# Will this change to a Trainium2 kernel pass its check?

The kernel runs 3 model parts in a row (nemotron, olmoe, olmo) on the 8 cores of one Trainium2 chip. It is written with Tile and Bass and kept as a source tree under src/, which a build step joins into one file. The check builds it, runs it in the instruction-level simulator with the race detector on, and compares the outputs with a reference. The source before the change passes.

## The change

~~~diff
--- a/src/nemotron/stages.py
+++ b/src/nemotron/stages.py
@@ -40,7 +40,7 @@
     center_rows(L)
     keep_warm(L, 2)
     L.wu = {}
-    L.stream.load("first", k_q_v(L) + up_proj(L, 0, 0, 2) + out_proj(L))
+    L.stream.load("first", k_q_v(L) + up_proj(L, 0, 0, 2) + up_proj(L, 0, 2, 4) + out_proj(L))
 def attend(L):
     transposed(L)
     double_trig(L)
@@ -56,14 +56,14 @@
         L.stream.load("late", late_vectors(L))
         attention(L, lambda h, mix: L.xchg.gather([(L.mix_all[h][:], mix[:])]))
 def project_and_share(L):
-    loads = up_proj(L, 0, 2, 4) + up_proj(L, 0, 4, 6) + up_proj(L, 0, 6, 7)
-    L.stream.load("second", loads, L.xchg.sends_to(L.mix_all[1]))
+    loads = up_proj(L, 0, 4, 6) + up_proj(L, 0, 6, 8) + up_proj(L, 1, 0, 1)
+    L.stream.load("second", loads, L.xchg.sends_to(L.mix_all[0]))
     gains2(L)
     project_out(L)
     clear_own(L)
     with L.block("x2"):
         last = send_x2(L)
-    cuts = [(0, 7, 8)] + [(n, r, r + 2) for n in (1, 2) for r in range(0, CORES, 2)]
+    cuts = [(1, 1, 2)] + [(n, r, r + 2) for n in (1, 2) for r in range(0, CORES, 2)][1:]
     loads = [up_proj(L, *cut) for cut in cuts] + [down_proj(L, g) for g in range(3)]
     L.stream.load("third", sum(loads, []), [last])
 def widen(L):
~~~

## Review

The change moves weight loads between the "first", "second" and "third" groups in src/nemotron/stages.py and changes the send that gates "second". What do lines 1-80 of that file show about the order of these loads and their readers?

~~~text
$ cat -n src/nemotron/stages.py | sed -n '1,80p'
1	from src.common.hw import CORES, LN_EXP
2	from src.common.layer import Layer
3	from src.common.matmul import keep_warm
4	from src.common.rows import TO_OWNER
5	from src.nemotron.attention import attention
6	from src.nemotron.config import GROUP, KT, TB, XC
7	from src.nemotron.constants import (
8	    copy_own_columns, double_trig, make_constants, make_late_constants, make_selections, make_token_identity,
9	    ones_under,
10	)
11	from src.nemotron.ffn import Down, up
12	from src.nemotron.finish import (
13	    clear_own, own_columns, own_residual, own_selectors, own_stats, sum_taken,
14	)
15	from src.nemotron.loads import down_proj, inputs, k_q_v, late_vectors, out_proj, up_proj, vectors
16	from src.nemotron.norms import (
17	    center_rows, gains2, norm1_stats, norm2_rows, norm2_stats, norm2_sums, rope_columns, scale2, stats, transposed,
18	)
19	from src.nemotron.oproj import project_out, send_x2
20	from src.nemotron.plan import PLAN
21	from src.nemotron.qkv import project_k
22	def open_layer(program):
23	    return Layer(program, "nemotron", 0, PLAN)
24	def start(L):
25	    constants = L.program.constants
26	    constants.make_first()
27	    loads = inputs(L)
28	    gain, bias, angles = vectors(L)
29	    L.stream.load("x", loads, beside=(L.program.semaphore("ones"), lambda: ones_under(L), L.x))
30	    L.stream.load_small("gain", gain, lane="side_gain")
31	    L.stream.load_small("bias", bias, lane="side_bias")
32	    L.stream.load_small("angles", angles)
33	    L.nc.scalar.preload_act_table_set(LN_EXP)
34	    L.program.read_core_index()
35	    constants.make_identity()
36	    make_token_identity(L)
37	    make_constants(L)
38	    constants.make_float()
39	    keep_warm(L, 18)
40	    center_rows(L)
41	    keep_warm(L, 2)
42	    L.wu = {}
43	    L.stream.load("first", k_q_v(L) + up_proj(L, 0, 0, 2) + out_proj(L))
44	def attend(L):
45	    transposed(L)
46	    double_trig(L)
47	    project_k(L, 0, XC)
48	    stats(L)
49	    rope_columns(L)
50	    project_k(L, XC, KT)
51	    make_late_constants(L)
52	    copy_own_columns(L)
53	    norm1_stats(L)
54	    make_selections(L)
55	    with L.block("mix", counted=False):
56	        L.stream.load("late", late_vectors(L))
57	        attention(L, lambda h, mix: L.xchg.gather([(L.mix_all[h][:], mix[:])]))
58	def project_and_share(L):
59	    loads = up_proj(L, 0, 2, 4) + up_proj(L, 0, 4, 6) + up_proj(L, 0, 6, 7)
60	    L.stream.load("second", loads, L.xchg.sends_to(L.mix_all[1]))
61	    gains2(L)
62	    project_out(L)
63	    clear_own(L)
64	    with L.block("x2"):
65	        last = send_x2(L)
66	    cuts = [(0, 7, 8)] + [(n, r, r + 2) for n in (1, 2) for r in range(0, CORES, 2)]
67	    loads = [up_proj(L, *cut) for cut in cuts] + [down_proj(L, g) for g in range(3)]
68	    L.stream.load("third", sum(loads, []), [last])
69	def widen(L):
70	    keep_warm(L, 12, "warm_up")
71	    scale2(L, 0)
72	    up(L, {
73	        4: lambda: scale2(L, 1), 6: lambda: own_columns(L, 0), 8: lambda: own_columns(L, 1),
74	        12: lambda: scale2(L, 2), 14: lambda: own_columns(L, 2), 16: lambda: norm2_sums(L),
75	        17: lambda: norm2_stats(L), 18: lambda: own_stats(L), 20: lambda: norm2_rows(L), 21: lambda: own_selectors(L),
76	    })
77	def narrow(L, x, meanwhile):
78	    down = L.down = Down(L)
79	    for g in range(2):
80	        down.block_a(g)
~~~

The lines show these three groups: "first" at line 43, "second" at line 60 after mix_all[1] sends, "third" at line 68 after the instruction that send_x2 returns. What do up_proj, out_proj and down_proj in src/nemotron/loads.py allocate, and does up_proj fix a tile by its first row cut?

~~~text
$ cat -n src/nemotron/loads.py | sed -n '1,80p'
1	from src.common.hw import BF16, CORES, F32
2	from src.common.stream import Load, LONG
3	from src.nemotron.config import D, DOWN_CUTS, FF, HEADS, KT, ROT, T, TH, TQ, XB, XC
4	def in_blocks(w):
5	    return w.rearrange("(b p c) f -> p b c f", b=XB, p=128)
6	def inputs(L):
7	    L.x = L.placed_all([TH + 1, 2, D // XB], BF16, "x", XB)
8	    x = L.ins["x"].rearrange("(a p) (b f) -> b p a f", p=TH, b=XB)
9	    return [Load(L.x[b], x[b], out=L.x[b][0:TH], piece=None) for b in range(XB)]
10	def vectors(L):
11	    ins = L.ins
12	    L.wd = [
13	        [L.w_down.tile([128, hi - lo, 1024], BF16, f"wd{g}{lo}") for lo, hi in zip(cuts, cuts[1:])]
14	        for g, cuts in enumerate(DOWN_CUTS)
15	    ]
16	    L.b_row = L.wd[2][0][:].rearrange("b i f -> b (i f)")[:, 0 : D // XB]
17	    L.trig = L.wd[2][1][0 : 2 * TQ, 0, 0 : T // TQ * ROT].rearrange("p (s f) -> p s f", f=ROT)
18	    L.trig2 = L.wd[2][1][0 : 2 * TQ, 1, 0 : T // TQ * ROT * 2].rearrange("p (s k f) -> p s k f", k=2, f=ROT)
19	    L.junk = L.wd[1][2][0:TH, 0, :]
20	    L.nc.vector.memset(L.b_row.bitcast(F32), 0.0)
21	    L.g1 = L.small.tile([128, KT], BF16, "g1")
22	    g1 = L.g1[:].rearrange("p (b c) -> p b c", b=XB)
23	    return [
24	        Load(L.g1, ins["g_a"][:].rearrange("(b p c) -> p b c", b=XB, p=128), out=g1)
25	    ], [
26	        Load(L.wd[2][0], ins["b_a"][:].rearrange("(b f) -> b f", b=XB), out=L.b_row[0:XB])
27	    ], [
28	        Load(L.wd[2][1], ins[name].rearrange("(q s) f -> q s f", q=TQ), out=L.trig[i * TQ : (i + 1) * TQ])
29	        for i, name in enumerate(("cos", "sin"))
30	    ]
31	def late_vectors(L):
32	    L.gb2_rows = L.small.tile([KT, 2, 128], BF16, "gb2_rows")
33	    return [
34	        Load(L.gb2_rows, L.ins[name][:].rearrange("(k p) -> k p", p=128), out=L.gb2_rows[:, i, :])
35	        for i, name in enumerate(("g_m", "b_m"))
36	    ]
37	def k_q_v(L):
38	    L.wk = L.placed_all([128, XC, 128], BF16, "wk", XB)
39	    L.wq = L.placed_all([128, 4, 384], BF16, "wq", KT // 4)
40	    L.wv = L.placed_all([128, XC, 128], BF16, "wv", XB)
41	    wk, wq, wv = (in_blocks(L.ins[name]) for name in ("w_k", "w_q", "w_v"))
42	    cuts = [divmod(4 * k, XC) for k in range(KT // 4)]
43	    return (
44	        [Load(L.wk[b], wk[:, b], piece=LONG) for b in range(XB)]
45	        + [Load(L.wq[k], wq[:, b, c : c + 4], piece=LONG) for k, (b, c) in enumerate(cuts)]
46	        + [Load(L.wv[b], wv[:, b], piece=LONG) for b in range(XB)]
47	    )
48	def out_proj(L):
49	    L.wo = L.placed_all([128, CORES, 384], BF16, "wo", HEADS)
50	    wo = L.ins["w_o"].rearrange("(r h p) f -> h p r f", r=8, h=3)
51	    return [Load(L.wo[h], wo[h]) for h in range(HEADS)]
52	def up_proj(L, n, lo, hi):
53	    wu = L.ins["w_up"].rearrange("(r n p) f -> n p r f", r=8, n=3)
54	    tile = L.w_up.tile([128, hi - lo, FF // CORES], BF16, f"wu{n}_{lo}")
55	    for r in range(lo, hi):
56	        L.wu[n, r] = tile[:, r - lo]
57	    return [Load(tile, wu[n][:, lo:hi])]
58	def down_proj(L, g):
59	    wd = L.ins["w_down"].rearrange("(i p) f -> p i f", p=128)
60	    cuts = DOWN_CUTS[g]
61	    return [
62	        Load(L.wd[g][k], wd[:, lo:hi, g * 1024 : (g + 1) * 1024]) for k, (lo, hi) in enumerate(zip(cuts, cuts[1:]))
63	    ]
~~~

loads.py line 54 names a tile wu{n}_{lo}, so the change makes wu0_6 two rows, which takes in the row of wu0_7, and splits the two-row wu1_0 into wu1_0 and wu1_1 with one row each. Which offsets does src/nemotron/plan.py give these names and their pool?

~~~text
$ cat -n src/nemotron/plan.py | sed -n '1,80p'
1	from src.common.arena import PAGES, Plan, SBUF_BYTES, STRIP_A
2	from src.common.exchange import Shared
3	from src.common.hw import BF16, CORES, KIB
4	from src.nemotron.config import GROUP, HEADS, NO, T, TA
5	WORK = PAGES[12]
6	SMALL = PAGES[19]
7	_WORK = {
8	    "x0": 0, "x1": 6144, "u": 12288, "wk0": 22272, "wk1": 25344, "wv0": 28416, "wv1": 31488,
9	    "wq": 34560, "wo": 52992,
10	    "mix_all0": 0, "mix_all1": 3072, "mix_all2": 6144,
11	    "x2_all0": 12288, "x2_all1": 15360, "x2_all2": 18432, "part": 21504, "h2": 22272,
12	    "rows2": 36864, "x2_own": 40320, "relu0": 50304, "relu1": 51072, "relu2": 51840,
13	    "part_a": 52992, "part_a2": 57088, "part_b": 59136, "parts_a": 62208, "parts_a2": 40704, "parts_b": 42752,
14	    "resid": 0, "rows_a": 6144, "sel_b": 20992,
15	}
16	_WORK |= {f"hid{f}": 46848 + 384 * f for f in range(9)}
17	_WORK |= {f"wq{k}": _WORK["wq"] + 3072 * k for k in range(6)}
18	_WORK |= {f"wo{h}": _WORK["wo"] + 6144 * h for h in range(3)}
19	BANKS = {
20	    "b_a": (7,), "c_row": (6,), "xt": range(6), "tabs": (3,), "rstd": (3,), "rep1": (0,),
21	    "kk": (7,), "z": (5, 6, 4), "zv": (2,), "kr": (2,), "vp": (3,),
22	    "gr_k": (1,), "gr_q": (7,), "gr_v": (3,), "gr_up": (3,),
23	    "s": (1, 0, 7), "pt": (1, 0, 7), "o": (5, 6, 3),
24	    "cb": (4,), "gb2": (3,), "x2_ps": (3, 4, 6), "sums": (5,), "tot": (7,), "c_own": (3,),
25	    "rep2": (4,),
26	    "up": (0, 1, 2, 5, 6),
27	    "down_a0": (3, 4), "down_a1": (7, 0), "down_a2": (3, 4), "down_b": (1, 3, 7),
28	    "resid": (2, 5, 6), "rows_a": (2, 5, 6, 0), "rows_rest": (3, 4),
29	    "warm": (7,), "warm_x": (6,), "warm_heads": (2,), "warm_up": (6,),
30	}
31	PLAN = Plan(
32	    places={name: WORK + at for name, at in _WORK.items()} | {"rows_rest": STRIP_A},
33	    areas={
34	        "w_down": (PAGES[0], 54 * KIB),
35	        "w_up": (PAGES[6], 54 * KIB),
36	        "small": (SMALL, SBUF_BYTES - SMALL),
37	    },
38	    banks=BANKS,
39	    warm="warm",
40	    blocks={
41	        "mix": (HEADS, {"mix_all": Shared([128, CORES, T], BF16, HEADS)}),
42	        "x2": (NO + 1, {"x2_all": Shared([128, CORES, T], BF16, NO), "part": Shared([2 * CORES, 2, T], BF16)}),
43	        "sum": (4, {"parts_a": Shared([TA, 2 * GROUP], BF16)}),
44	    },
45	)
~~~

Line 60 of stages.py hands the sends of mix_all to the loader as its third argument, and loads.py line 2 points to src/common/stream.py. How does Stream.load apply its after argument, and on which queue and semaphores do the loads go?

~~~text
$ cat -n src/common/stream.py | sed -n '1,80p'
1	from collections import namedtuple
2	from src.common.order import wait_for
3	LANES = 10
4	SHORT = 2304
5	LONG = 4096
6	Load = namedtuple("Load", "tile src out piece", defaults=(None, SHORT))
7	def by_partition(w, rows):
8	    return w.rearrange("(p k) c -> p k c", k=rows)
9	class Stream:
10	    def __init__(self, tc):
11	        self.tc, self.nc = tc, tc.nc
12	        self.lanes = [tc.alloc_semaphore(f"lane{k}") for k in range(LANES)]
13	        self.side = {}
14	        self.issued = 0
15	        self.last = {}
16	    def load(self, name, loads, after=(), beside=None):
17	        done, count = {}, {}
18	        with self.tc.tile_critical(name=f"load_{name}", done=done) as section:
19	            for one in loads:
20	                k = self.issued % LANES
21	                self.issued += 1
22	                before = count.get(k, 0)
23	                if k in self.last:
24	                    self.nc.sync.wait_ge(self.lanes[k], before)
25	                self._start(self.nc.sync, one, self.lanes[k])
26	                count[k] = before + 16
27	                done[self.lanes[k], count[k]] = [one.tile]
28	                self.last[k] = one.tile
29	            if beside is not None:
30	                sem, trace, tiles = beside
31	                for inst in trace():
32	                    inst.then_inc(sem, 1)
33	                done[sem, len(tiles)] = tiles
34	        for one in after:
35	            wait_for(self.tc, section, one)
36	    def load_small(self, name, loads, lane="side"):
37	        if lane not in self.side:
38	            self.side[lane] = self.tc.alloc_semaphore(lane)
39	        sem = self.side[lane]
40	        done = {(sem, 16 * len(loads)): [one.tile for one in loads]}
41	        with self.tc.tile_critical(name=f"side_{name}", done=done):
42	            self.nc.scalar.wait_ge(sem, 0)
43	            for one in loads:
44	                self._start(self.nc.scalar, one, sem)
45	    def load_now(self, out, src):
46	        self.nc.scalar.dma_start(out=out, in_=src)
47	    @staticmethod
48	    def _start(engine, one, sem):
49	        kw = {} if one.piece is None else {"max_dma_last_dim": one.piece}
50	        out = one.tile[:] if one.out is None else one.out
51	        engine.dma_start(out=out, in_=one.src, **kw).then_inc(sem, 16)
~~~

stages.py line 60 calls sends_to, and plan.py line 2 points to src/common/exchange.py. Which instructions does sends_to return, and how do gather and its semaphores order the sends and receives?

~~~text
$ cat -n src/common/exchange.py | sed -n '1,80p'
1	from collections import namedtuple
2	from contextlib import contextmanager
3	import concourse.bass as bass
4	from src.common.hw import ALL, CORES
5	from src.common.order import drop_waits
6	from src.common.routes import arms, dst_on, EVERY_ENGINE, FAR_ENGINES, mask_between, port_rows, PORTS, route
7	Shared = namedtuple("Shared", "shape dtype count clear", defaults=(None, False))
8	Piece = namedtuple("Piece", "place src whole ranks first", defaults=(0,))
9	class Exchange:
10	    def __init__(self, tc, arena):
11	        self.tc, self.arena = tc, arena
12	        self.sends = {}
13	        self.cc = None
14	        self.free = []
15	        self.ends, self.sources = None, []
16	    @contextmanager
17	    def block(self, name, outs, sems, counted=True, dram=()):
18	        with self.tc.collective(
19	            replica_groups=ALL, sems=sems + counted, shared_outs=[t[:] for t in outs] + list(dram), stream=name
20	        ) as self.cc:
21	            self.arena.pin(outs)
22	            self.free = list(self.cc.sems)
23	            self.ends, self.sources = self.free.pop() if counted else None, []
24	            yield self
25	            if self.sources:
26	                total = len(self.sources) * self.tc.nc.gpsimd.remote_dma_broadcast_local_sem_inc
27	                self.cc.wait_inc(self.ends, total, acquire_for_writing=self.sources, block_collective=True)
28	            self.arena.unpin(outs)
29	        assert not self.free, f"{name}: {len(self.free)} semaphores too many"
30	    def take(self):
31	        return self.free.pop(0)
32	    def gather(self, pairs, pattern="R p t -> S p R t", whole=None):
33	        return self._broadcast(pairs, whole, repeat=pattern)
34	    def stack(self, dst, src):
35	        rest = "a f" if len(src.shape) == 3 else "f"
36	        return self.gather([(dst, src)], f"R p {rest} -> S (R p) {rest}")
37	    def scatter(self, pairs, pattern="R p S t -> S p R t"):
38	        return self._broadcast(pairs, None, rearrange=pattern)
39	    @contextmanager
40	    def not_counted(self):
41	        ends, self.ends = self.ends, None
42	        yield
43	        self.ends = ends
44	    def _broadcast(self, pairs, whole, **pattern):
45	        sem = self.take()
46	        total = sum(self._send_all(dst, src, sem, **pattern) for dst, src in pairs)
47	        self.cc.wait_inc(sem, total, acquire=[dst for dst, _ in pairs] if whole is None else whole)
48	        return self.cc.last_trigger
49	    def _send_all(self, dst, src, sem, **pattern):
50	        inc = self.cc.remote_dma_broadcast_einops(dst, src, remote_sem=sem, local_sem=self.ends, **pattern)
51	        self.sends.setdefault(dst.tensor.name, []).append(self.cc.last_trigger)
52	        if self.ends is not None:
53	            self.sources.append(src)
54	        return inc
55	    def received(self, inst, tile):
56	        return drop_waits(self.tc, inst, self.sends_to(tile), "the receive semaphore covers the send to oneself")
57	    def sends_to(self, tile):
58	        return self.sends[tile[:].tensor.name]
59	    def collect(self, pieces, engines=EVERY_ENGINE):
60	        sems = [self.take() for _ in pieces]
61	        for arm, me in arms(self.tc):
62	            for one, sem in zip(pieces, sems):
63	                if me in one.ranks:
64	                    pnc, rid, mask = route(arm, 0)
65	                    self.cc.remote_dma(
66	                        one.place(me)[one.first :], one.src[one.first :], remote_sem=sem, pid=pnc, routing_id=rid,
67	                        dma_engine_mask=mask & engines,
68	                    )
69	            if me == 0:
70	                for one, sem in zip(pieces, sems):
71	                    total = sum((mask_between(arm, r, 0) & engines).bit_count() for r in one.ranks)
72	                    self.cc.wait_inc(sem, total, acquire=one.whole)
73	    def pairs(self, dst, src, apart, whole):
74	        sem = self.take()
75	        for arm, me in arms(self.tc):
76	            if me >= apart:
77	                pnc, rid, mask = route(arm, me - apart)
78	                self.cc.remote_dma(dst, src, remote_sem=sem, pid=pnc, routing_id=rid, dma_engine_mask=mask)
79	            else:
80	                self.cc.wait_inc(sem, mask_between(arm, me + apart, me).bit_count(), acquire=whole)
~~~

plan.py line 35 gives w_up 54 KiB from PAGES[6]; stream.py lines 20-28 rotate ten lanes; exchange.py line 58 returns stored triggers. The hazards are a w_up overlap, lanes that shift, sync blocked early by "first", and the mix_all waits. How does Area place wu tiles?

~~~text
$ cat -n src/common/arena.py | sed -n '1,80p'
1	from collections import namedtuple
2	from concourse import mybir
3	from src.common.hw import KIB
4	SBUF_BYTES = 212864
5	PAGE = 8 * KIB
6	FIXED = 0
7	STRIP_A, STRIP_B, STRIP_C, STRIP_D = 52224, 107520, 121856, 209664
8	PAGES = [
9	    start + PAGE * n
10	    for start, count in ((3 * KIB, 6), (58368, 6), (113664, 1), (135936, 9))
11	    for n in range(count)
12	]
13	_ENDS = sorted([FIXED, STRIP_A, STRIP_B, STRIP_C, STRIP_D, *PAGES]) + [SBUF_BYTES]
14	assert all(hi - lo == PAGE for lo, hi in zip(_ENDS, _ENDS[1:]) if lo in PAGES)
15	BANK = 2 * KIB
16	BANKS = 8
17	Plan = namedtuple("Plan", "places areas banks warm blocks")
18	def bytes_of(shape, dtype):
19	    free = mybir.dt.size(dtype)
20	    for n in shape[1:]:
21	        free *= n
22	    return -(-free // 32) * 32
23	class Arena:
24	    def __init__(self, tc, stack):
25	        self.sbuf = stack.enter_context(tc.tile_pool(name="arena", bufs=1))
26	        self.psum = stack.enter_context(tc.psum_pool(name="banks", bufs=1))
27	        self.spans = {}
28	        self.pinned = {}
29	    def tile(self, shape, dtype, name, at):
30	        end = at + bytes_of(shape, dtype)
31	        assert 0 <= at and end <= SBUF_BYTES, f"{name}: bytes {at} .. {end} are outside the arena"
32	        for other, (lo, hi) in self.pinned.items():
33	            assert end <= lo or hi <= at, f"{name} lies on {other}, which other cores may still write"
34	        tile = self.sbuf.tile(shape, dtype, name=name, offset=at)
35	        self.spans[tile[:].tensor.name] = (at, end)
36	        return tile
37	    def bank(self, k, shape, dtype, name):
38	        assert 0 <= k < BANKS and bytes_of(shape, dtype) <= BANK, f"{name} does not fit in bank {k}"
39	        return self.psum.tile(shape, dtype, name=name, offset=BANK * k)
40	    def pin(self, tiles):
41	        for tile in tiles:
42	            name = tile[:].tensor.name
43	            self.pinned[name] = self.spans[name]
44	    def unpin(self, tiles):
45	        for tile in tiles:
46	            del self.pinned[tile[:].tensor.name]
47	class Area:
48	    def __init__(self, arena, start, size):
49	        self.arena, self.next, self.end = arena, start, start + size
50	    def tile(self, shape, dtype, name):
51	        at, self.next = self.next, self.next + bytes_of(shape, dtype)
52	        assert self.next <= self.end, f"{name}: the area is {self.next - self.end} bytes too small"
53	        return self.arena.tile(shape, dtype, name, at)
54	class Slots:
55	    def __init__(self, arena, places):
56	        self.arena, self.places, self.turn = arena, places, 0
57	    def tile(self, shape, dtype, name):
58	        at = self.places[self.turn % len(self.places)]
59	        self.turn += 1
60	        return self.arena.tile(shape, dtype, name, at)
61	class BankRings:
62	    def __init__(self, arena, rings):
63	        self.arena, self.rings = arena, rings
64	        self.turn = dict.fromkeys(rings, 0)
65	    def tile(self, shape, dtype, name, ring):
66	        banks = self.rings[ring]
67	        k = banks[self.turn[ring] % len(banks)]
68	        self.turn[ring] += 1
69	        return self.arena.bank(k, shape, dtype, name)
~~~

stream.py line 2 takes wait_for from src/common/order.py, which applies to each element of the after argument. What do wait_for and drop_waits do, and which side waits?

~~~text
$ cat -n src/common/order.py | sed -n '1,80p'
1	from concourse import mybir
2	def wait_for(tc, inst, one, reason="the DMA engines are reserved for the exchange"):
3	    tc.add_manual_dep(
4	        inst, one.ins.name,
5	        mybir.DependencyInfo(mybir.DependencyClass.Sync, mybir.DependencyReason.DATA),
6	        reason=reason,
7	    )
8	def drop_waits(tc, inst, others, reason):
9	    for other in others:
10	        tc.declare_no_dep(inst.ins, other.ins, reason=reason)
11	    return inst
12	def settle(engine, tiles):
13	    engine.clobber_nop([engine.lower_ap(t[:]) for t in tiles])
14	def landed(engine, tiles):
15	    engine.keepalive_nop([engine.lower_ap(t[:]) for t in tiles])
~~~

order.py line 3 gives one sync edge. stages.py line 11 takes up from src/nemotron/ffn.py. Which rows does up read, and in which order?

~~~text
$ cat -n src/nemotron/ffn.py | sed -n '1,80p'
1	from src.common.evacuate import copy_out, times
2	from src.common.hw import ACT, BF16, CORES, F32
3	from src.common.matmul import accumulate
4	from src.nemotron.config import FF_T, GROUP, GROUPS, HALF, NO, T, TA, TB
5	from src.nemotron.qkv import correct, gain_rows
6	LATE_UP = 2
7	def up(L, between):
8	    nc = L.nc
9	    banks = L.banks("up")
10	    L.hid = L.placed_all([128, T], BF16, "hid", FF_T)
11	    where = [(banks[f % 5], (f // 5) * 256) for f in range(FF_T)]
12	    order = [(n, r) for n in range(NO) for r in range(CORES)]
13	    early, late = order[:-LATE_UP], order[-LATE_UP:]
14	    def mm(f, n, r, lo=0, hi=T):
15	        ps, c0 = where[f]
16	        accumulate(
17	            L, ps[:, c0 + lo : c0 + hi], [(L.wu[n, r][:, f * 128 : (f + 1) * 128], L.h2[:, n, r, lo:hi])],
18	            start=(n, r) == order[0] and f < 5, stop=(n, r) == order[-1], check=False,
19	        )
20	    for j, (n, r) in enumerate(early):
21	        if j in between:
22	            between[j]()
23	        for f in range(FF_T):
24	            mm(f, n, r, 0, 194)
25	    gb = L.gb["up"][:, 0 : 2 * FF_T].rearrange("p (f i) -> p f i", i=2)
26	    for b in range(5):
27	        for f in range(b, FF_T, 5):
28	            for n, r in late:
29	                mm(f, n, r, T, 194)
30	        for f in range(b, FF_T, 5):
31	            ps, c0 = where[f]
32	            copy_out(L, b, gb[:, f, :], ps[:, c0 + T : c0 + 194])
33	    def tokens(f):
34	        for n, r in late:
35	            mm(f, n, r)
36	    def finish(f):
37	        ps, c0 = where[f]
38	        out = ps[:, c0 : c0 + T]
39	        correct(L, out, gr, L.rows2[:, f, :])
40	        relu = L.placed([128, T], F32, f"relu{f % 3}")
41	        nc.scalar.activation(out=relu[:], in_=out, func=ACT.Relu)
42	        times(L, L.hid[f][:], relu[:], relu[:])
43	    tokens(0)
44	    gr = gain_rows(L, "up")
45	    for f in range(1, FF_T):
46	        tokens(f)
47	        if f >= 2:
48	            finish(f - 2)
49	    finish(FF_T - 2)
50	    finish(FF_T - 1)
51	class Down:
52	    def __init__(self, L):
53	        self.L = L
54	        self.part_a = L.placed([TA, 2 * GROUP], BF16, "part_a")
55	        self.part_a2 = L.placed([TA, GROUP], BF16, "part_a2")
56	        self.part_b = L.placed([2 * TB, GROUPS, HALF], BF16, "part_b")
57	    def _add(self, g, outs, tokens):
58	        L = self.L
59	        for i, w in enumerate(tile[:, i] for tile in L.wd[g] for i in range(tile.shape[1])):
60	            for q in range(2):
61	                cols = slice(HALF * q, HALF * (q + 1))
62	                accumulate(L, outs[q], [(L.hid[i][:, tokens], w[:, cols])], start=i == 0, stop=i == FF_T - 1)
63	    def block_a(self, g):
64	        banks = self.L.banks(f"down_a{g}")
65	        self._add(g, [bank[:] for bank in banks], slice(0, TA))
66	        out, first = (self.part_a, GROUP * g) if g < 2 else (self.part_a2, 0)
67	        for q in range(2):
68	            at = first + HALF * q
69	            copy_out(self.L, q, out[:, at : at + HALF], banks[q][:])
70	    def block_b(self, g):
71	        bank = self.L.bank("down_b", g)
72	        self._add(g, [bank[TB * q : TB * (q + 1), :] for q in range(2)], slice(TA, T))
73	        copy_out(self.L, g, self.part_b[:, g, :], bank[:])
~~~

The stages lines show attention called at line 57 with a gather per head h. In src/nemotron/attention.py, in what order do heads 0, 1 and 2 call send, and what is still computed after the send of head 0?

~~~text
$ cat -n src/nemotron/attention.py | sed -n '80,130p'
80	    gr["q"] = gain_rows(L, "q")
81	    stat_rows(L, rep[0], (1, 2))
82	    next(parts)
83	    fix(0)
84	    h0.rotate()
85	    next(parts)
86	    fix(1)
87	    fix(2)
88	    h1.rotate()
89	    project_v(L, 0, 2)
90	    h0.scores()
91	    project_v(L, 2, KT - LATE_V)
92	    h0.exp()
93	    h2.rotate()
94	    h1.masked()
95	    project_v(L, KT - LATE_V, KT, part="gains")
96	    gain_columns(L, [L.zv], "v")
97	    L.nc.scalar.copy(out=L.rstd_bc[:], in_=L.rstd_ps[:, 0:T])
98	    h0.normalize()
99	    h1.scores()
100	    gr["v"] = gain_rows(L, "v")
101	    h0.transpose()
102	    h1.exp()
103	    project_v(L, KT - LATE_V, KT, part="tokens")
104	    h2.masked()
105	    correct(L, L.zv[:, 0:T], gr["v"], L.rows[:, 0])
106	    values(L)
107	    h2.scores()
108	    values_2(L)
109	    h2.exp()
110	    h1.normalize()
111	    keep_warm(L, 1, "warm_heads")
112	    send(0, h0.mixed())
113	    keep_warm(L, 1, "warm_heads")
114	    h1.transpose()
115	    h2.normalize()
116	    keep_warm(L, 1, "warm_heads")
117	    h2.transpose()
118	    send(1, h1.mixed())
119	    keep_warm(L, 1, "warm_heads")
120	    send(2, h2.mixed())
121	    keep_warm(L, 4, "warm_heads")
122	    c_on_all(L)
~~~

arena.py lines 51-53 bump w_up, and 24 rows are cut once each, though row bytes await FF. The earlier lines use FF, T, KT and XB without values. What are they in src/nemotron/config.py, so that the bytes of one w_up row and the count of loads per group can be worked out?

~~~text
$ cat -n src/nemotron/config.py | sed -n '1,50p'
1	from src.common.hw import CORES, EIGHT_WAY
2	T = 192
3	D = 3072
4	ROT = 32
5	HEADS = 3
6	FF = 9216
7	KT = D // 128
8	NO = 3
9	FF_T = FF // CORES // 128
10	GROUP = 1024
11	GROUPS = D // GROUP
12	HALF = GROUP // 2
13	EPS = 1e-5
14	TH = 96
15	TP = T + 128 - TH
16	TA, TB = 128, T - 128
17	RA, RB = TA // CORES, TB // CORES
18	C_COLS = 128
19	XB = 2
20	XC = KT // XB
21	TQ = 24
22	DOWN_CUTS = ((0, 3, 6, 9), (0, 3, 6, 9), (0, 3, 6, 8, 9))
23	def input_shard_spec():
24	    cols = (None, EIGHT_WAY)
25	    return {
26	        "w_q": cols,
27	        "w_k": cols,
28	        "w_v": cols,
29	        "w_o": cols,
30	        "w_up": cols,
31	        "w_down": (EIGHT_WAY, None),
32	    }
~~~

attention.py lines 112-120 send heads 0, 1, 2 in order, and FF/CORES*2 is 2304 bytes. stream.py line 18 hands done to tile_critical, so the library decides base counts of lanes. Which docs pages explain tile_critical and done?

~~~text
$ grep -rnE 'tile_critical|done=|manual_schedule' docs
(library or docs, not printed)
~~~

The docs grep pointed to 02-tile.md lines 118-176. What do those say of section entry, counts and shared semaphores?

~~~text
$ cat -n docs/trainium-docs/programming-models/02-tile.md | sed -n '116,178p'
(library or docs, not printed)
~~~

The docs, 02-tile.md lines 147-157, showed that the values in done= count from the section's entry, so that sections can share a semaphore. Other w_up users stay open. Does the changed kernel come through the check with these hazards weighed?

## Verdict

1. The change moves wu0_2 into "first", puts rows 4 to 7 of n=0 and row 0 of n=1 in "second", starts "third" at (1,1,2), and gates "second" on the mix_all[0] send instead of mix_all[1].
2. Memory: each row is 2304 bytes. The cuts 2+2+2+2+1+1+6+8 give 24 rows, 55296 bytes, exactly the 54 KiB of w_up (plan.py line 35, arena.py lines 51-52). The plan's WORK places lie past it. A further user stays open.
3. Coverage: ffn.py lines 12-17 read each (n, r); each still has one slice, and wu1_0 and wu1_1 are distinct names.
4. Lanes: "first" has 15 loads, so "late" and "second" shift by one lane; from (1,2,4) on the indices match again. stream.py line 24 waits for the earlier count, and by 02-tile.md line 147 the values in done= count from the section's entry. No count is ambiguous.
5. Gate: head 0 is sent first (attention.py line 112), and order.py calls the wait a reservation of DMA engines.
6. The heaviest risk, a blocked sync queue, has no cycle: head 0's send needs "first" and not "second". Likely it passes.

Forecast: passes.

## The check

~~~text
tile_stack_nemotron_olmoe_olmo.py: 51 modules, 2785 lines
Relative error of output 0 in the simulator: 6.282e-03
Relative error of output 1 in the simulator: 7.238e-03
Relative error of output 2 in the simulator: 8.804e-03
1 passed
~~~

## What the pass rests on

The check passed on the changed kernel with three output errors below 1e-2, so it met no race. The lane wait of stream.py line 24 guards wu0_2, the 14th load counting x's two and thus on lane 3 behind wk1. Does the check fail once that one wait asks for no count within "first"?

In "first", wk1 is load index 3 and the moved wu0_2 is index 13, so both use lane 3. The wait in stream.py line 24 holds wu0_2 until the 16 increments of wk1 are counted. With its value set to 0 for this lane and section, both DMAs can be in flight together, so the wait for 16, which stands for wk1, can be met by increments of either load. The race detector should report a SemaphoreRace on lane3.

~~~diff
--- a/src/common/stream.py
+++ b/src/common/stream.py
@@ -21,7 +21,7 @@
                 self.issued += 1
                 before = count.get(k, 0)
                 if k in self.last:
-                    self.nc.sync.wait_ge(self.lanes[k], before)
+                    self.nc.sync.wait_ge(self.lanes[k], 0 if (name, k) == ("first", 3) else before)
                 self._start(self.nc.sync, one, self.lanes[k])
                 count[k] = before + 16
                 done[self.lanes[k], count[k]] = [one.tile]
~~~

The build should accept the kernel, and the run should stop with a SemaphoreRace on lane3, where increments of the wk1 and wu0_2 loads are not ordered against the wait for 16.

~~~text
tile_stack_nemotron_olmoe_olmo.py: 51 modules, 2785 lines
E   concourse.bass_interp.WorkerRaceCondition: Worker process crashed during simulation: 1 (exit code 1), 2 (exit code 1), 3 (exit code 1), 4 (exit code 1), 5 (exit code 1), 6 (exit code 1), 7 (exit code 1), 8 (exit code 1)
E   Worker 1 raised bass_rust.SemaphoreRace: SP (I-255) increments semaphore 104:lane3 from 16 to 32 and is not ordered after PE (I-6296)'s wait for it >= 16, which can be met by SP (I-241) (incremented it to 16) and also by this update: on hardware the wait may pass after either.
E   (The other workers' errors are in this exception's `raised`, and on stderr.)
1 failed
~~~

## Why

The changed kernel passed, as forecast. In "first", wu0_2 now takes lane3 as its second load, after wk1; by the index count, wo0 held that turn before the change. Line 24 of src/common/stream.py makes SP wait for lane3's first 16 increments before it starts wu0_2. The break run set only that wait's value to 0, and worker 1 raised a SemaphoreRace: PE's wait for lane3 >= 16 could be met by SP's increment to 16 and also by the one from 16 to 32. The runs do not isolate the new gate on mix_all[0] or the new w_up cuts. To carry away: with the count wait before lane3's second load in "first", the source before and the changed kernel passed; with that count at 0 in the changed kernel, two increments could meet one wait.

Read before the verdict: src/nemotron/stages.py:1-80, src/nemotron/loads.py:1-80, src/nemotron/plan.py:1-80, src/common/stream.py:1-80, src/common/exchange.py:1-80, src/common/arena.py:1-80, src/common/order.py:1-80, src/nemotron/ffn.py:1-80, src/nemotron/attention.py:80-130, src/nemotron/config.py:1-50, docs/trainium-docs/programming-models/02-tile.md:116-178.
